# Will this change to a Trainium2 kernel pass its check?

The kernel runs 3 model parts in a row (ditl, mixerb, mamba370) on the 8 cores of one Trainium2 chip. It is written with Tile and Bass and kept as a source tree under src/, which a build step joins into one file. The check builds it, runs it in the instruction-level simulator with the race detector on, and compares the outputs with a reference. The source before the change passes.

## The change

~~~diff
--- a/src/ditl/attention.py
+++ b/src/ditl/attention.py
@@ -23,37 +23,34 @@
         a.exponentials(1)
         v.append(qkv.values(prog, sec, 3))
         a.ready = qkv.copy_values(prog, 1, v[3])
-        a.exped[2] = mod.rest(prog, sec, a.exped[2])
+        a.scores(4)
         a.values(0)
         a.values(1)
         a.scale("b")
+        a.exped[2] = mod.rest(prog, sec, a.exped[2])
+        a.turn("b")
+        a.scores(5)
         a.lent = own.turn(prog, sec, a.filled[1])
-        a.turn("b")
-        a.scores(4, 5, 6, 7)
+        a.scores(6, 7)
         a.rows(2)
+        idle.keep_warm(prog, sec, ST_BANKS[0], 1)
+        a.rows(3, dve)
         a.exponentials(2)
-        a.rows(3, dve)
-        idle.keep_warm(prog, sec, S_BANKS[0], 1)
         a.exponentials(3)
+        idle.keep_warm(prog, sec, S_BANKS[2], 1)
+        a.values(2)
+        a.values(3)
+        a.scale("a")
+        a.turn("a")
         queries = [a.queries(g) for g in range(4)]
         sec.hold(pe, *queries, *prog.both("kz"), sb("val"), sb("ident"), sb("neg_max"), *prog.both("probT"), sb("mixed"))
         sec.hold(act, *queries, *prog.both("probT"), *prog.banks.pairs)
         sec.hold(dve, sb("stat2"), sb("neg_max"), sb("val"), sb("mixed"), sb("qz_a1"), *prog.banks.pairs)
-def attend_rest(prog):
-    sb = prog.sb
-    with prog.section("attention_a") as sec:
-        a = Attention(prog, sec)
-        a.values(2)
-        a.values(3)
-        a.scale("a")
-        a.turn("a")
-        sec.hold(prog.pe, sb("val"), sb("ident"), *prog.both("probT"), sb("mixed"))
-        sec.hold(prog.dve, sb("stat2"), sb("mixed"), prog.banks.pair(O_BANKS[0] // 2))
 class Attention:
     def __init__(self, prog, sec):
         self.prog, self.sec = prog, sec
         self.max, self.filled, self.exped, self.valued = {}, {}, {}, {}
-        self.ready, self.tiles = None, 0
+        self.tiles = 0
     def queries(self, group):
         return self.prog.sb(f"qz_{'ba'[group // 2]}{group % 2}")
     def scores(self, *units):
@@ -92,7 +89,7 @@
     def values(self, group):
         prog, nc, sb, pe, head = self.prog, self.prog.nc, self.prog.sb, self.prog.pe, group % 2
         prob = sb(f"probT_{head}")
-        pe.after(self.exped.get(2 * group + 1), self.ready)
+        pe.after(self.exped[2 * group + 1], self.ready, self.sent if group == 2 else None)
         for i in range(2):
             out = prog.banks.f32(O_BANKS[i])[:, head * 66 : head * 66 + 65]
             for kt in range(4):
@@ -113,5 +110,6 @@
         for i in range(2):
             inst = nc.tensor.transpose(out[:, i, :], sb("mixed")[:, i, :], sb("ident")[:])
         dve.after(pe.up(inst))
-        self.sec.free(dve.up(nc.vector.tensor_copy(dest[:].rearrange("p (b r) t -> p b (r t)", b=2), out)), dest)
+        self.sent = dve.up(nc.vector.tensor_copy(dest[:].rearrange("p (b r) t -> p b (r t)", b=2), out))
+        self.sec.free(self.sent, dest)
 
--- a/src/ditl/loads.py
+++ b/src/ditl/loads.py
@@ -23,7 +23,7 @@
     down = ins["ditl_w_down"]
     mats = [matrix(sb(n), m, run=1024) for n, m in (("w_o", ins["ditl_w_o"][:, :]), ("w_up", ins["ditl_w_up"][:, :]),
                                                     ("w_dn_0", down[0:256, :]), ("w_dn_1", down[256:512, :]))]
-    return [(mod, parts)] + mats
+    return [(mod, parts)] + mats[:2], mats[2:]
 def sliced(prog):
     sb, ins, pid = prog.sb, prog.ins, prog.rank["pool"]
     own = [(sb("xo")[32 * i : 32 * i + 32, :], ins["ditl_x"][bass.ds(pid * 32 + 256 * i, 32), :]) for i in range(2)]
--- a/src/ditl/plan.py
+++ b/src/ditl/plan.py
@@ -11,15 +11,14 @@
 def attend(prog):
     attention.attend(prog)
     prog.exchange.gather("mod_b", prog.sb("mod_mine_b"))
-    prog.exchange.scatter("mix_b", prog.sb("mixT_b"))
+    for half in "ba":
+        prog.exchange.scatter("mix_" + half, prog.sb("mixT_" + half))
     mod.add_rest(prog)
     own.biases(prog)
 def project(prog):
     exchange, sb = prog.exchange, prog.sb
     proj.first(prog)
     exchange.gather("h2_b", sb("h2_b"))
-    attention.attend_rest(prog)
-    exchange.scatter("mix_a", sb("mixT_a"))
     proj.second(prog)
     for name in ("root_b", "h2_a", "root_a"):
         exchange.gather(name, sb(name))
--- a/src/ditl/proj.py
+++ b/src/ditl/proj.py
@@ -20,9 +20,9 @@
 def second(prog):
     sb, pe, dve = prog.sb, prog.pe, prog.dve
     with prog.section("proj_a") as sec:
+        done = attend_out(prog, sec, "a")
         rooted = deviation(prog, sec, sb("root_b"), range(FT), EPS, SQUARE_BANK)
         fold.scale(prog, sec)
-        done = attend_out(prog, sec, "a")
         rounded = residual(prog, sec, "a", done)
         fold.bias(prog, sec)
         centered = center(prog, sec, sb("h2_a"), sb("x1h_a"), SUM_BANK, rounded)
--- a/src/schedule.py
+++ b/src/schedule.py
@@ -62,7 +62,7 @@
         exchange.settle("sp", ["w_in", "w_om", "cd1", "cu1", "td1", "vec_b"])
         mamba.finish(prog)
 def load_ditl(prog):
-    prog.stream.run("loads_ditl", ditl_loads.rest(prog), after=prog.sb("mod_all_a"))
+    prog.stream.run("loads_ditl", ditl_loads.rest(prog)[0], after=prog.sb("mod_all_a"))
 def load_own(prog):
     vec = prog.sb("vec_b")
     prog.read_rank("pool")
@@ -71,7 +71,7 @@
 def load_down(prog):
     vec = prog.sb("vec_b")
     vectors = vector_rows(vec, mixerb_loads.vectors(prog.ins)) + mamba_loads.vectors(prog, vec)
-    loads = [(vec, vectors)] + mixerb_loads.rows(prog) + mixerb_loads.block(prog, 0, run=1024)[0:3]
+    loads = ditl_loads.rest(prog)[1] + [(vec, vectors)] + mixerb_loads.rows(prog) + mixerb_loads.block(prog, 0, run=1024)[0:3]
     prog.stream.run("loads_down", loads, after=prog.sb("h2_all_b"))
 def load_later(prog):
     loads = mixerb_loads.block(prog, 0)[3:] + mamba_loads.heads(prog) + mixerb_loads.block(prog, 1)[0:3]
~~~

## Review

The change moves values, scale and turn of attention half a into the first section, and moves the scatter of mix_a and the w_dn loads. What does the current src/ditl/attention.py do, line by line, before the change?

~~~text
$ cat -n src/ditl/attention.py | sed -n '1,80p'
1	from concourse import mybir
2	from src.common import idle
3	from src.ditl import mod, own, qkv
4	from src.ditl.config import HALF, ROW_AT
5	ALU, ACTF, BF16 = mybir.AluOpType, mybir.ActivationFunctionType, mybir.dt.bfloat16
6	X = mybir.AxisListType.X
7	UNITS = [(qt, head) for half in (1, 0) for head in (0, 1) for qt in (2 * half, 2 * half + 1)]
8	S_BANKS, ST_BANKS, O_BANKS = (0, 1, 2), (3, 4, 5), (6, 7)
9	TURN_AT = 512
10	def attend(prog):
11	    sb, pe, act, dve = prog.sb, prog.pe, prog.act, prog.dve
12	    with prog.section("attention") as sec:
13	        a = Attention(prog, sec)
14	        a.scores(0, 1, 2)
15	        v = [qkv.values(prog, sec, 0)]
16	        a.scores(3)
17	        a.rows(0)
18	        v.append(qkv.values(prog, sec, 1))
19	        a.exponentials(0)
20	        a.rows(1)
21	        v.append(qkv.values(prog, sec, 2))
22	        qkv.copy_values(prog, 0, v[1])
23	        a.exponentials(1)
24	        v.append(qkv.values(prog, sec, 3))
25	        a.ready = qkv.copy_values(prog, 1, v[3])
26	        a.exped[2] = mod.rest(prog, sec, a.exped[2])
27	        a.values(0)
28	        a.values(1)
29	        a.scale("b")
30	        a.lent = own.turn(prog, sec, a.filled[1])
31	        a.turn("b")
32	        a.scores(4, 5, 6, 7)
33	        a.rows(2)
34	        a.exponentials(2)
35	        a.rows(3, dve)
36	        idle.keep_warm(prog, sec, S_BANKS[0], 1)
37	        a.exponentials(3)
38	        queries = [a.queries(g) for g in range(4)]
39	        sec.hold(pe, *queries, *prog.both("kz"), sb("val"), sb("ident"), sb("neg_max"), *prog.both("probT"), sb("mixed"))
40	        sec.hold(act, *queries, *prog.both("probT"), *prog.banks.pairs)
41	        sec.hold(dve, sb("stat2"), sb("neg_max"), sb("val"), sb("mixed"), sb("qz_a1"), *prog.banks.pairs)
42	def attend_rest(prog):
43	    sb = prog.sb
44	    with prog.section("attention_a") as sec:
45	        a = Attention(prog, sec)
46	        a.values(2)
47	        a.values(3)
48	        a.scale("a")
49	        a.turn("a")
50	        sec.hold(prog.pe, sb("val"), sb("ident"), *prog.both("probT"), sb("mixed"))
51	        sec.hold(prog.dve, sb("stat2"), sb("mixed"), prog.banks.pair(O_BANKS[0] // 2))
52	class Attention:
53	    def __init__(self, prog, sec):
54	        self.prog, self.sec = prog, sec
55	        self.max, self.filled, self.exped, self.valued = {}, {}, {}, {}
56	        self.ready, self.tiles = None, 0
57	    def queries(self, group):
58	        return self.prog.sb(f"qz_{'ba'[group // 2]}{group % 2}")
59	    def scores(self, *units):
60	        prog, nc, sb, pe, dve = self.prog, self.prog.nc, self.prog.sb, self.prog.pe, self.prog.dve
61	        for u in units:
62	            (qt, head), out = UNITS[u], prog.banks.f32(S_BANKS[u % 3])
63	            pe.after(self.max.get(u - 3), self.filled.get((u - 3) // 2), self.lent if u == 6 else None)
64	            m = pe.up(nc.tensor.matmul(out, self.queries(u // 2)[:, qt % 2 * 128 : (qt % 2 + 1) * 128], sb(f"kz_{head}")[:], start=True, stop=True))
65	            dve.after(m)
66	            self.max[u] = dve.up(nc.vector.tensor_reduce(sb("neg_max")[:, u : u + 1], out, X, ALU.max, negate=True))
67	    def rows(self, group, lane=None):
68	        prog, nc, sb, pe, lane = self.prog, self.prog.nc, self.prog.sb, self.prog.pe, lane or self.prog.act
69	        at, bank = ROW_AT[group % 2], prog.banks.f32(S_BANKS[(2 * group + 1) % 3])
70	        pe.after(self.max[2 * group + 1])
71	        for i in range(2):
72	            u = 2 * group + i
73	            inst = nc.tensor.matmul(bank[at : at + 1, i * 128 : (i + 1) * 128], sb("neg_max")[:, u : u + 1], sb("ident")[:], start=True, stop=True)
74	        lane.after(pe.up(inst))
75	        dst, src = self.queries(group)[at : at + 1, :], bank[at : at + 1, 0:HALF]
76	        self.filled[group] = lane.up(nc.scalar.copy(dst, src) if lane is prog.act else nc.vector.tensor_copy(dst, src))
77	    def exponentials(self, group):
78	        prog, nc, sb, pe, act, head = self.prog, self.prog.nc, self.prog.sb, self.prog.pe, self.prog.act, group % 2
79	        prob = sb(f"probT_{head}")
80	        pe.after(self.filled[group])
~~~

What do the value, scale and turn steps of src/ditl/attention.py wait on, and which banks do they write?

~~~text
$ cat -n src/ditl/attention.py | sed -n '80,120p'
80	        pe.after(self.filled[group])
81	        for pair in range(2):
82	            n = self.tiles
83	            self.tiles += 1
84	            out = prog.banks.f32(ST_BANKS[n % 3])
85	            pe.after(self.exped.get(n - 3))
86	            for i in range(2):
87	                kt = 2 * pair + i
88	                inst = nc.tensor.matmul(out[:, i * HALF : (i + 1) * HALF], sb(f"kz_{head}")[:, kt * 128 : (kt + 1) * 128], self.queries(group)[:],
89	                                        start=True, stop=True)
90	            act.after(pe.up(inst), self.valued.get(group - 2))
91	            self.exped[n] = act.up(nc.scalar.activation(prob[:, 2 * pair : 2 * pair + 2, :].rearrange("p k q -> p (k q)"), out, ACTF.Exp))
92	    def values(self, group):
93	        prog, nc, sb, pe, head = self.prog, self.prog.nc, self.prog.sb, self.prog.pe, group % 2
94	        prob = sb(f"probT_{head}")
95	        pe.after(self.exped.get(2 * group + 1), self.ready)
96	        for i in range(2):
97	            out = prog.banks.f32(O_BANKS[i])[:, head * 66 : head * 66 + 65]
98	            for kt in range(4):
99	                inst = nc.tensor.matmul(out, prob[:, kt, i * 128 : (i + 1) * 128], sb("val")[:, kt, head, 0:65], start=kt == 0, stop=kt == 3)
100	        self.valued[group] = pe.up(inst)
101	    def scale(self, half):
102	        prog, nc, sb, dve = self.prog, self.prog.nc, self.prog.sb, self.prog.dve
103	        out = prog.banks.wide(O_BANKS[0] // 2, 132).rearrange("p b (h e) -> p b h e", h=2)
104	        inv = sb("stat2")[:].rearrange("p (b h) -> p b h", b=2)
105	        dve.after(self.valued[1 if half == "b" else 3])
106	        dve.after(dve.up(nc.vector.reciprocal(inv, out[:, :, :, 64])))
107	        self.scaled = dve.up(nc.vector.tensor_tensor(sb("mixed")[:].rearrange("p b (h e) -> p b h e", h=2), out[:, :, :, 0:64],
108	                                                     inv.unsqueeze(3).to_broadcast([128, 2, 2, 64]), ALU.mult))
109	    def turn(self, half):
110	        prog, nc, sb, pe, dve = self.prog, self.prog.nc, self.prog.sb, self.prog.pe, self.prog.dve
111	        dest, out = sb("mixT_" + half), prog.banks.pair(O_BANKS[0] // 2)[:].bitcast(BF16).rearrange("p (b c) -> p b c", b=2)[:, :, TURN_AT : TURN_AT + 128]
112	        pe.after(self.scaled)
113	        for i in range(2):
114	            inst = nc.tensor.transpose(out[:, i, :], sb("mixed")[:, i, :], sb("ident")[:])
115	        dve.after(pe.up(inst))
116	        self.sec.free(dve.up(nc.vector.tensor_copy(dest[:].rearrange("p (b r) t -> p b (r t)", b=2), out)), dest)
~~~

The lines showed attend_rest with values, scale and turn of half a in its own section, on banks 6 and 7, with mixed and mixT_a. In which order does src/schedule.py run the loads, the gathers and the compute, and what stands beside load_ditl and load_down?

~~~text
$ cat -n src/schedule.py | sed -n '1,80p'
1	from src.common import consts, idle
2	from src.common.loading import vector_rows
3	from src.common.program import Program
4	from src.ditl import ffn, finish, qkv
5	from src.ditl import loads as ditl_loads
6	from src.ditl import plan as ditl
7	from src.mamba370 import loads as mamba_loads
8	from src.mamba370 import plan as mamba
9	from src.mamba370 import setup as mamba_setup
10	from src.mixerb import fold, gains
11	from src.mixerb import loads as mixerb_loads
12	from src.mixerb import plan as mixer
13	from src.mixerb import sums as mixer_sums
14	def run(tc, ins, outs):
15	    prog = Program(tc, ins, outs)
16	    with tc.manual_schedule(), prog.exchange.open() as handle:
17	        prog.exchange.attach(handle)
18	        sb, exchange = prog.sb, prog.exchange
19	        prog.stream.run("loads_vectors", ditl_loads.vectors(prog), "act")
20	        prog.stream.run("loads_first", ditl_loads.first(prog))
21	        consts.first(prog)
22	        qkv.frame(prog)
23	        ditl.modulate(prog)
24	        load_own(prog)
25	        load_ditl(prog)
26	        ditl.begin(prog)
27	        ditl.attend(prog)
28	        ditl.project(prog)
29	        consts.later(prog)
30	        load_down(prog)
31	        ditl.feed_forward(prog)
32	        exchange.let_pass("y0_all_b")
33	        exchange.gather("y0_rest", sb("y0_b")[:, 6:8, :])
34	        load_later(prog)
35	        gains.spread(prog, 0)
36	        fold.scale(prog, 0)
37	        fold.add_up(prog, 0)
38	        mixer.mix(prog, 0, sb("y0_all_b"))
39	        mamba_setup.diagonals(prog)
40	        ffn.down(prog, "a", 0)
41	        gains.spread(prog, 1)
42	        mixer.add(prog, 0, "x2", sb("y0_b")[:, 0:6, :], sb("x2_own"))
43	        load_last(prog)
44	        fold.scale(prog, 1)
45	        ffn.down(prog, "a", 1)
46	        fold.add_up(prog, 1)
47	        exchange.let_pass("x2_all")
48	        exchange.scatter_parts("part_a")
49	        mixer.mix(prog, 1, sb("x2_all"))
50	        idle.table(prog, "exp")
51	        mamba_setup.fold_gain(prog)
52	        finish.finish(prog, "a")
53	        mixer.add(prog, 1, "y1", sb("x2_own")[:], sb("y1"))
54	        mamba.share_stats(prog)
55	        exchange.let_pass("y1_all")
56	        exchange.gather("y0_a", sb("y0_a"))
57	        mamba_setup.join(prog)
58	        finish.store(prog, "b")
59	        mamba.run(prog)
60	        mixer_sums.store(prog)
61	        finish.store(prog, "a")
62	        exchange.settle("sp", ["w_in", "w_om", "cd1", "cu1", "td1", "vec_b"])
63	        mamba.finish(prog)
64	def load_ditl(prog):
65	    prog.stream.run("loads_ditl", ditl_loads.rest(prog), after=prog.sb("mod_all_a"))
66	def load_own(prog):
67	    vec = prog.sb("vec_b")
68	    prog.read_rank("pool")
69	    loads = ditl_loads.sliced(prog) + [(vec, mamba_loads.own_taps(prog, vec))] + mixerb_loads.own(prog)
70	    prog.stream.run("loads_own", loads, "pool")
71	def load_down(prog):
72	    vec = prog.sb("vec_b")
73	    vectors = vector_rows(vec, mixerb_loads.vectors(prog.ins)) + mamba_loads.vectors(prog, vec)
74	    loads = [(vec, vectors)] + mixerb_loads.rows(prog) + mixerb_loads.block(prog, 0, run=1024)[0:3]
75	    prog.stream.run("loads_down", loads, after=prog.sb("h2_all_b"))
76	def load_later(prog):
77	    loads = mixerb_loads.block(prog, 0)[3:] + mamba_loads.heads(prog) + mixerb_loads.block(prog, 1)[0:3]
78	    prog.stream.run("loads_later", loads, after=prog.sb("y0_all_b"))
79	def load_last(prog):
80	    prog.read_rank("sp")
~~~

The schedule runs begin, attend, project, later constants, load_down, feed_forward. Hazards to settle: stream order, bank 3 and 5 use, and banks 6 and 7. Which files does src/ hold, so that the stream and the sections can be opened?

~~~text
$ wc -l src/*
     1 src/NAME
   206 src/build.py
    27 src/common/arena.py
    14 src/common/banks.py
    44 src/common/consts.py
     4 src/common/elementwise.py
    40 src/common/exchange.py
     7 src/common/idle.py
    39 src/common/lanes.py
    13 src/common/loading.py
   168 src/common/memory_map.py
    61 src/common/mlp.py
    24 src/common/norms.py
    34 src/common/own_norm.py
    28 src/common/program.py
    21 src/common/store.py
    28 src/common/stream.py
   116 src/ditl/attention.py
     9 src/ditl/config.py
    34 src/ditl/ffn.py
    27 src/ditl/finish.py
    28 src/ditl/fold.py
    35 src/ditl/loads.py
    59 src/ditl/mod.py
    38 src/ditl/norm1.py
    24 src/ditl/own.py
    33 src/ditl/plan.py
    67 src/ditl/proj.py
    79 src/ditl/qkv.py
     8 src/main.py
    15 src/mamba370/config.py
    19 src/mamba370/conv.py
    53 src/mamba370/decay.py
    31 src/mamba370/loads.py
    51 src/mamba370/mixing.py
    20 src/mamba370/norm.py
    54 src/mamba370/out.py
    61 src/mamba370/plan.py
    33 src/mamba370/proj.py
    38 src/mamba370/setup.py
    41 src/mixerb/channel_mix.py
    51 src/mixerb/channel_norm.py
    13 src/mixerb/config.py
    30 src/mixerb/fold.py
    14 src/mixerb/gains.py
    28 src/mixerb/loads.py
    11 src/mixerb/plan.py
    34 src/mixerb/sums.py
    52 src/mixerb/token_mix.py
    30 src/mixerb/token_norm.py
    82 src/schedule.py
  2077 total
~~~

The stream hazard is open. Which engine issues the loads in src/common/stream.py, and what does the after argument wait for?

~~~text
$ cat -n src/common/stream.py | sed -n '1,28p'
1	RING = {"sp": 5, "act": 4, "pool": 3}
2	class Queue:
3	    def __init__(self, tc, name, engine):
4	        self.engine = engine
5	        self.sems = [tc.alloc_semaphore(f"stream_{name}{i}") for i in range(RING[name])]
6	        self.paced = tc.alloc_semaphore(f"paced_{name}")
7	        self.issued, self.landed = 0, [0] * RING[name]
8	class Stream:
9	    def __init__(self, prog):
10	        self.prog = prog
11	        tc, nc = prog.tc, prog.nc
12	        self.queues = {n: Queue(tc, n, e) for n, e in (("sp", nc.sync), ("act", nc.scalar), ("pool", nc.gpsimd))}
13	    def run(self, name, loads, queue="sp", after=None):
14	        q, done = self.queues[queue], {}
15	        start = list(q.landed)
16	        with self.prog.tc.tile_critical(name=name, done=done):
17	            if after is not None:
18	                q.engine.keepalive_nop([q.engine.lower_ap(after[:])]).then_inc(q.paced, 1)
19	                done[(q.paced, 1)] = [after[:]]
20	            for tensor, pieces in loads:
21	                i = q.issued % len(q.sems)
22	                if q.landed[i] > start[i]:
23	                    q.engine.wait_ge(q.sems[i], q.landed[i] - start[i])
24	                for dst, src in pieces:
25	                    q.engine.dma_start(dst, src).then_inc(q.sems[i], 16)
26	                    q.landed[i] += 16
27	                done.setdefault((q.sems[i], q.landed[i] - start[i]), []).append(tensor[:])
28	                q.issued += 1
~~~

The section hazards are open. How do sections, hold, free, after and up work in src/common/lanes.py?

~~~text
$ cat -n src/common/lanes.py | sed -n '1,39p'
1	ENGINES = ("pe", "act", "dve", "pool")
2	class Lane:
3	    def __init__(self, tc, name, engine):
4	        self.name, self.eng, self.n = name, engine, 0
5	        self.sem = tc.alloc_semaphore("lane_" + name)
6	    def up(self, inst):
7	        inst.then_inc(self.sem, 1)
8	        self.n += 1
9	        return (self, self.n)
10	    def after(self, *marks):
11	        for m in marks:
12	            if m is not None:
13	                self.eng.wait_ge(m[0].sem, m[1])
14	class Section:
15	    def __init__(self, prog, name):
16	        self.prog, self.name, self.done, self.held = prog, name, {}, []
17	    def __enter__(self):
18	        for lane in self.prog.lanes:
19	            lane.n = 0
20	        self.guard = self.prog.tc.tile_critical(name=self.name, done=self.done)
21	        self.guard.__enter__()
22	        return self
23	    def free(self, mark, *tensors):
24	        self.done.setdefault((mark[0].sem, mark[1]), []).extend(t[:] for t in tensors)
25	    def hold(self, lane, *tensors):
26	        self.held.append((lane, tensors))
27	    def loaded(self, sem, count, *tensors):
28	        self.done.setdefault((sem, count), []).extend(t[:] for t in tensors)
29	    def __exit__(self, kind, value, trace):
30	        if kind is None:
31	            for lane, tensors in [h for h in self.held if h[0].n]:
32	                self.free((lane, lane.n), *tensors)
33	            for lane in self.prog.lanes:
34	                if lane.n:
35	                    self.done.setdefault((lane.sem, lane.n), [])
36	        return self.guard.__exit__(kind, value, trace)
37	def make_lanes(tc):
38	    nc = tc.nc
39	    return [Lane(tc, n, e) for n, e in zip(ENGINES, (nc.tensor, nc.scalar, nc.vector, nc.gpsimd))]
~~~

The moved rest of the modulation is an open hazard for the PSUM banks. Which banks, waits and tiles does src/ditl/mod.py use in rest, and what is returned?

~~~text
$ cat -n src/ditl/mod.py | sed -n '1,59p'
1	from concourse import mybir
2	from src.common import idle
3	ALU, X = mybir.AluOpType, mybir.AxisListType.X
4	BANK, COND_BANK = 6, 4
5	REST_BANK = 5
6	FIRST = {"a": 0, "b": 16}
7	def project(prog, sec):
8	    nc, sb, pe, act = prog.nc, prog.sb, prog.pe, prog.act
9	    w, cond, mine, ps = sb("w_mod_a"), sb("cond"), sb("mod_mine_a"), prog.banks.f32(BANK)
10	    idle.table(prog, "silu")
11	    row, col = sb("cond_in"), prog.banks.f32(COND_BANK)[:, 0:1]
12	    m = pe.up(nc.tensor.matmul(col, row[:], sb("ones_row")[0:1, 0:1], start=True, stop=True))
13	    sec.free(m, row, sb("ones_row"))
14	    act.after(m)
15	    m = act.up(nc.scalar.activation(cond[:], col, mybir.ActivationFunctionType.Silu))
16	    sec.free(m, prog.banks.pair(COND_BANK // 2))
17	    pe.after(m)
18	    for g in range(mine.shape[1]):
19	        inst = nc.tensor.matmul(ps[:, g : g + 1], w[:, g * 128 : (g + 1) * 128], cond[:], start=True, stop=True)
20	    m = pe.up(inst)
21	    sec.free(m, w, cond)
22	    act.after(m)
23	    m = act.up(nc.scalar.copy(mine[:], ps[:, 0 : mine.shape[1]]))
24	    sec.free(m, mine, prog.banks.pair(BANK // 2))
25	    idle.table(prog, "exp")
26	def rest(prog, sec, free):
27	    nc, sb = prog.nc, prog.sb
28	    prog.pe.after(free)
29	    w, cond, mine, ps = sb("w_mod_b"), sb("cond"), sb("mod_mine_b"), prog.banks.f32(REST_BANK)
30	    for g in range(mine.shape[1]):
31	        inst = nc.tensor.matmul(ps[:, g : g + 1], w[:, g * 128 : (g + 1) * 128], cond[:], start=True, stop=True)
32	    m = prog.pe.up(inst)
33	    sec.free(m, w, cond)
34	    prog.act.after(m)
35	    m = prog.act.up(nc.scalar.copy(mine[:], ps[:, 0 : mine.shape[1]]))
36	    sec.free(m, mine)
37	    return m
38	def add_up(prog, sec, part):
39	    nc, sb, dve = prog.nc, prog.sb, prog.dve
40	    every, first = sb("mod_all_" + part), FIRST[part]
41	    out = sb("mod")[:, first : first + every.shape[2]]
42	    dve.after(dve.up(nc.vector.tensor_reduce(out, every[:].rearrange("p r g -> p g r"), X, ALU.add)))
43	    m = dve.up(nc.vector.tensor_tensor(out, out, sb("col_m")[:, first : first + every.shape[2]], ALU.add))
44	    sec.free(m, every, sb("col_m"), sb("mod"))
45	    return m
46	def first(prog):
47	    with prog.section("mod_a") as sec:
48	        project(prog, sec)
49	def add_rest(prog):
50	    with prog.section("mod_sum") as sec:
51	        add_up(prog, sec, "b")
52	def add_ones(prog):
53	    nc, col, pool = prog.nc, prog.sb("col_m"), prog.pool
54	    with prog.section("mod_ones") as sec:
55	        for c in (1, 4):
56	            m = pool.up(nc.gpsimd.tensor_scalar(col[:, 8 * c : 8 * c + 8], col[:, 8 * c : 8 * c + 8], 1.0, None, ALU.add))
57	        sec.free(m, col)
58	def view(prog):
59	    return prog.sb("mod")[:].rearrange("p (c t) -> p c t", c=6)
~~~

The changed order in proj_a is open. What do first and second of src/ditl/proj.py wait on, and which banks do deviation and attend_out use?

~~~text
$ cat -n src/ditl/proj.py | sed -n '1,67p'
1	from concourse import mybir
2	from src.common import idle
3	from src.common.elementwise import along
4	from src.common.own_norm import center, deviation, squares
5	from src.ditl import fold
6	from src.ditl.config import EPS, FT, GATE1, OWN
7	from src.ditl.mod import view
8	ALU = mybir.AluOpType
9	BANKS = {"b": (0, 1), "a": (4, 6)}
10	SUM_BANK, SQUARE_BANK, WARM_BANK = 2, 3, 5
11	def first(prog):
12	    sb, pe, dve = prog.sb, prog.pe, prog.dve
13	    with prog.section("proj_b") as sec:
14	        rounded = residual(prog, sec, "b", attend_out(prog, sec, "b"))
15	        idle.keep_warm(prog, sec, WARM_BANK, 1)
16	        squares(prog, sec, sb("h2_b")[:], center(prog, sec, sb("h2_b"), sb("x1h_b"), SUM_BANK, rounded))
17	        complete(prog, sec, "b")
18	        sec.hold(pe, sb("w_o"), sb("mix_all_b"), sb("b_o_row"), sb("ones_row"))
19	        sec.hold(dve, sb("mod"), sb("xoT"))
20	def second(prog):
21	    sb, pe, dve = prog.sb, prog.pe, prog.dve
22	    with prog.section("proj_a") as sec:
23	        rooted = deviation(prog, sec, sb("root_b"), range(FT), EPS, SQUARE_BANK)
24	        fold.scale(prog, sec)
25	        done = attend_out(prog, sec, "a")
26	        rounded = residual(prog, sec, "a", done)
27	        fold.bias(prog, sec)
28	        centered = center(prog, sec, sb("h2_a"), sb("x1h_a"), SUM_BANK, rounded)
29	        squared = squares(prog, sec, sb("h2_a")[:], centered)
30	        complete(prog, sec, "a")
31	        idle.keep_warm(prog, sec, WARM_BANK, 2)
32	        deviation(prog, sec, sb("root_a"), range(FT), EPS, SQUARE_BANK, squared, rooted)
33	        idle.keep_warm(prog, sec, WARM_BANK, 6)
34	        sec.hold(pe, sb("w_o"), sb("mix_all_a"), sb("b_o_row"), sb("ones_row"))
35	        sec.hold(dve, sb("mod"), sb("xoT"))
36	def attend_out(prog, sec, half):
37	    nc, pe, w, mix = prog.nc, prog.pe, prog.sb("w_o"), prog.sb("mix_all_" + half)
38	    bias, ones = prog.sb("b_o_row"), prog.sb("ones_row")[0:1, 0:OWN]
39	    for i in range(FT):
40	        out = prog.banks.f32(BANKS[half][i // 4])[:, i % 4 * OWN : (i % 4 + 1) * OWN]
41	        nc.tensor.matmul(out, bias[:, i * 128 : (i + 1) * 128], ones, start=i % 4 == 0, stop=False, skip_group_check=True)
42	    done = []
43	    for b in range(2):
44	        out = prog.banks.f32(BANKS[half][b])
45	        for ft in range(4):
46	            for s in range(FT):
47	                f = (4 * b + ft) * 128
48	                inst = nc.tensor.matmul(out[:, ft * OWN : (ft + 1) * OWN], w[:, s, f : f + 128], mix[:, s, :],
49	                                        start=False, stop=s == FT - 1, skip_group_check=True)
50	        done.append(pe.up(inst))
51	    return done
52	def own_of(half):
53	    return slice(OWN, 2 * OWN) if half == "b" else slice(0, OWN)
54	def residual(prog, sec, half, done):
55	    nc, sb, dve, mod = prog.nc, prog.sb, prog.dve, view(prog)
56	    x1, x1h = sb("x1_" + half), sb("x1h_" + half)
57	    for b in range(2):
58	        tiles = slice(4 * b, 4 * b + 4)
59	        att = prog.banks.f32(BANKS[half][b])[:, 0:128].rearrange("p (f t) -> p f t", f=4)
60	        dve.after(done[b])
61	        dve.after(dve.up(nc.vector.tensor_tensor(x1[:, tiles, :], att, along(mod[:, GATE1, tiles], OWN), ALU.mult)))
62	        rounded = dve.up(nc.vector.tensor_tensor(x1h[:, tiles, :], x1[:, tiles, :], sb("xoT")[:, tiles, own_of(half)], ALU.add))
63	    sec.hold(dve, *(prog.banks.pair(b // 2) for b in BANKS[half]))
64	    return rounded
65	def complete(prog, sec, half):
66	    x1, dve = prog.sb("x1_" + half), prog.dve
67	    sec.free(dve.up(prog.nc.vector.tensor_tensor(x1[:], x1[:], prog.sb("xoT")[:, :, own_of(half)], ALU.add)), x1)
~~~

The place of the turn of the own rows relative to the scores moved. Which bank does src/ditl/own.py write and what does turn wait on?

~~~text
$ cat -n src/ditl/own.py | sed -n '1,24p'
1	from concourse import mybir
2	from src.ditl.mod import view
3	from src.ditl.config import B_DN, FT, GATE2, SHIFT2
4	ALU = mybir.AluOpType
5	BANK = 0
6	def turn(prog, sec, free):
7	    nc, sb, pe, act = prog.nc, prog.sb, prog.pe, prog.act
8	    xo, xoT, bank = sb("xo"), sb("xoT"), prog.banks.b16(BANK)
9	    pe.after(free)
10	    for ft in range(FT):
11	        inst = nc.tensor.transpose(bank[:, ft * 64 : (ft + 1) * 64], xo[:, ft * 128 : (ft + 1) * 128], sb("ident")[0:64, 0:64])
12	    m = pe.up(inst)
13	    sec.free(m, xo)
14	    act.after(m)
15	    copied = act.up(nc.scalar.copy(xoT[:].rearrange("p f t -> p (f t)"), bank[:, 0:512]))
16	    sec.free(copied, xoT)
17	    return copied
18	def biases(prog):
19	    nc, sb, pool = prog.nc, prog.sb, prog.pool
20	    mod, col, gated = view(prog), sb("col_a"), sb("gated")
21	    with prog.section("own_biases") as sec:
22	        nc.gpsimd.tensor_copy(sb("shift2")[:], mod[:, SHIFT2, :])
23	        m = pool.up(nc.gpsimd.tensor_tensor(gated[:], mod[:, GATE2, :], col[:, B_DN : B_DN + 8], ALU.mult))
24	        sec.free(m, sb("mod"), col, gated, sb("shift2"))
~~~

The proj lines showed deviation on SQUARE_BANK 3 with root_b, then center on bank 2. Which waits do deviation, center and squares make in src/common/own_norm.py?

~~~text
$ cat -n src/common/own_norm.py | sed -n '1,34p'
1	from concourse import mybir
2	from src.common.elementwise import across
3	from src.common.norms import inverse_root
4	ALU = mybir.AluOpType
5	N = 32
6	def feature_sum(prog, sec, out, tiles, *ready):
7	    nc, pe = prog.nc, prog.pe
8	    pe.after(*ready)
9	    for i, tile in enumerate(tiles):
10	        inst = nc.tensor.matmul(out, prog.sb("ones")[:], tile, start=i == 0, stop=i == len(tiles) - 1)
11	    sec.hold(pe, prog.sb("ones"))
12	    return pe.up(inst)
13	def center(prog, sec, out, x, bank, ready=None):
14	    nc, dve, tiles = prog.nc, prog.dve, x.shape[1]
15	    total = prog.banks.f32(bank)[:, 0:N]
16	    m = feature_sum(prog, sec, total, [x[:, f, :] for f in range(tiles)], ready)
17	    dve.after(m)
18	    m = dve.up(nc.vector.scalar_tensor_tensor(out[:], across(total, tiles), -1.0 / (128 * tiles), x[:], ALU.mult, ALU.add))
19	    sec.free(m, x)
20	    sec.free(m, out)
21	    sec.hold(dve, prog.banks.pair(bank // 2))
22	    return m
23	def squares(prog, sec, x, *ready):
24	    prog.dve.after(*ready)
25	    sec.hold(prog.dve, prog.sb("sq"))
26	    return prog.dve.up(prog.nc.vector.tensor_tensor(prog.sb("sq")[:, 0 : x.shape[1], :], x, x, ALU.mult))
27	def deviation(prog, sec, root, source, eps, bank, *ready):
28	    sq, total = prog.sb("sq"), prog.banks.f32(bank)[:, 0:N]
29	    m = feature_sum(prog, sec, total, [sq[:, f, :] for f in source], *ready)
30	    m = inverse_root(prog, root[:], total, eps, m, scale=1.0 / (128 * len(source)))
31	    sec.free(m, root)
32	    sec.hold(prog.pe, sq)
33	    sec.hold(prog.act, prog.sb("eps"), prog.banks.pair(bank // 2))
34	    return m
~~~

The keep_warm places moved to banks 3 and 2. What does keep_warm of src/common/idle.py write, and with which wait?

~~~text
$ cat -n src/common/idle.py | sed -n '1,7p'
1	SETS = {"silu": "silu_and_others", "exp": "natural_log_exp_and_others", "gelu": "gelu_apprx_tanh_and_others"}
2	def table(prog, name):
3	    prog.nc.scalar.preload_act_table_set(SETS[name])
4	def keep_warm(prog, sec, bank, n):
5	    for _ in range(n):
6	        inst = prog.nc.tensor.matmul(prog.banks.f32(bank), prog.sb("zeros")[:, 0:128], prog.sb("zeros")[:], start=True, stop=True)
7	    sec.free(prog.pe.up(inst), prog.sb("zeros"), prog.banks.pair(bank // 2))
~~~

keep_warm writes the whole bank. The w_dn tiles move to a later load; in which section does src/ditl/ffn.py first read them, and with which holds?

~~~text
$ cat -n src/ditl/ffn.py | sed -n '1,34p'
1	from concourse import mybir
2	from src.common import idle
3	from src.common.mlp import down_parts, rows_of, up_gelu
4	from src.common.elementwise import along
5	from src.ditl.config import FT, OWN
6	ALU = mybir.AluOpType
7	UP_BANKS, DOWN = (0, 1, 2, 3), ((4, (0, 1)), (5, (2, 3)), (6, (4, 5)), (7, (6, 7)))
8	def both(prog, half):
9	    with prog.section("ffn_" + half) as sec:
10	        _down(prog, sec, half, _up(prog, sec, half))
11	def up(prog, half):
12	    with prog.section("ffn_up_" + half) as sec:
13	        _up(prog, sec, half)
14	def down(prog, half, step):
15	    with prog.section(f"ffn_down_{half}{step}") as sec:
16	        _down(prog, sec, half, None, DOWN[2 * step : 2 * step + 2])
17	def _up(prog, sec, half):
18	    sb, h2, hid, root = prog.sb, prog.sb("h2_all_" + half), prog.sb("hid_" + half), prog.sb("root_all_" + half)
19	    idle.table(prog, "gelu")
20	    made = up_gelu(prog, sec, sb("w_up2"), [h2[:, :, ft, :] for ft in range(FT)], hid, sb("b_up")[:], UP_BANKS,
21	                   scale=(root[:].rearrange("p r t -> p (r t)"), sb("pre")))
22	    sec.hold(prog.act, hid, sb("b_up"), sb("pre"))
23	    sec.hold(prog.dve, root, sb("pre"))
24	    sec.hold(prog.pe, h2)
25	    return made
26	def _down(prog, sec, half, made, groups=DOWN):
27	    nc, sb, pool = prog.nc, prog.sb, prog.pool
28	    hid, x1 = sb("hid_" + half), sb("x1_" + half)
29	    w = prog.both("w_dn")
30	    down_parts(prog, sec, rows_of(w[0]) + rows_of(w[1]), hid, prog.both("part_" + half), made, groups)
31	    sec.hold(prog.pe, *w)
32	    if groups[-1] == DOWN[-1]:
33	        m = pool.up(nc.gpsimd.tensor_tensor(x1[:], x1[:], along(sb("gated")[:], OWN), ALU.add))
34	        sec.free(m, x1, sb("gated"))
~~~

Ring capacity stays open and is weighed as unlikely to fail. Does the changed kernel pass?

## Verdict

1. The change puts the second attention half into the first section, sends mix_a before proj_b, starts proj_a with attend_out, and loads w_dn in loads_down.
2. Banks 6 and 7: the section border ordered half b before half a. Now values(2) waits self.sent, the copy of turn("b"), which follows the scale of half b. scale("a") waits valued[3], later on PE than the transposes that read mixed.
3. Score banks: scores(4) waits max[1] and filled[0]; scores(5) waits max[2] and filled[1]; scores(6) waits the own-row copy through lent.
4. Banks 3 to 5: keep_warm on bank 3 follows values(1), which waited exped[3]. mod.rest waits the old exped[2], and the sixth score tile waits its returned copy. keep_warm on bank 2 follows the PE wait for filled[2].
5. rows(3) on DVE waits PE behind max[7]; exponentials(3) waits filled[3]. No cycle was found.
6. mixT_b and mixT_a: both copies are listed by free.
7. proj_a: attend_out uses banks 4 and 6, deviation 3, center 2. squares waits centered, behind the first deviation on PE.
8. loads_down waits when its five-semaphore ring wraps, and ffn_b waits for w_dn at its accesses.
9. Open: remote-send ring capacity with three adjacent sends was not read; it likely holds, since three gathers also stand together after proj_a.

Forecast: passes.

## The check

~~~text
tile_stack_ditl_mixerb_mamba370.py: 49 modules, 1918 lines
Relative error of output 0 in the simulator: 2.399e-03
Relative error of output 1 in the simulator: 4.913e-03
Relative error of output 2 in the simulator: 6.450e-03
1 passed
~~~

## What the pass rests on

The changed kernel passed, with relative errors up to 6.450e-03. The wait through self.sent looks redundant, since exponentials(3) on PE waits filled[3] from DVE. The lent wait has no such stand-in. Does scores(6) race with the own-row copy without lent?

The change puts scores(6, 7) right behind own.turn on PE. own.turn transposes xo into bank 0, and ACT then copies that bank into xoT. Unit 6 also writes bank 0, and the lent mark makes PE wait for that copy. The other marks of unit 6, max[3] and filled[1], were reached before the transposes began, so they say nothing of the copy. Without lent, PE can overwrite bank 0 while ACT still has to read it, an unordered write and read of the same PSUM bytes.

~~~diff
--- a/src/ditl/attention.py
+++ b/src/ditl/attention.py
@@ -57,7 +57,7 @@
         prog, nc, sb, pe, dve = self.prog, self.prog.nc, self.prog.sb, self.prog.pe, self.prog.dve
         for u in units:
             (qt, head), out = UNITS[u], prog.banks.f32(S_BANKS[u % 3])
-            pe.after(self.max.get(u - 3), self.filled.get((u - 3) // 2), self.lent if u == 6 else None)
+            pe.after(self.max.get(u - 3), self.filled.get((u - 3) // 2))
             m = pe.up(nc.tensor.matmul(out, self.queries(u // 2)[:, qt % 2 * 128 : (qt % 2 + 1) * 128], sb(f"kz_{head}")[:], start=True, stop=True))
             dve.after(m)
             self.max[u] = dve.up(nc.vector.tensor_reduce(sb("neg_max")[:, u : u + 1], out, X, ALU.max, negate=True))
~~~

Data race: the race detector should report a RaceCondition on PSUM pair 0, between the ACT copy of own.turn that reads bank 0 and the PE matmul of scores(6) that writes it.

~~~text
tile_stack_ditl_mixerb_mamba370.py: 49 modules, 1918 lines
E   concourse.bass_interp.WorkerRaceCondition: Worker process crashed during simulation: 1 (exit code 1), 2 (exit code 1), 3 (exit code 1), 4 (exit code 1), 5 (exit code 1), 6 (exit code 1), 7 (exit code 1), 8 (exit code 1)
E   Worker 1 raised bass_rust.PsumBankConflict: PSUM bank conflict (core 0): Activation READ(pair0) and the earlier PE WRITE(pair0) both use PSUM bank 0, partitions 0-31, and nothing orders them: the earlier instruction is PE instruction #191 and engine Activation is only synchronized with PE instructions through #190. Two engines may not access one 2048-byte PSUM bank within the same 32-partition quadrant at the same time, reads included and whether or not their bytes overlap (here partitions 0-127 on PE and 0-127 on Activation): the bank is one single-ported RAM per partition and the hardware does not arbitrate. On trn2 the NEFF runs to completion and NRT reports TRAINIUM_NC_ERROR_TYPE_PSUM_COLLISION (NRT_EXEC_COMPLETED_WITH_ERR, code 1004), a colliding read can return corrupted data and a colliding Activation or DVE write is mostly dropped; measured for every pairing of a PE write, an Activation read or write and a DVE read or write in one block, clean across quadrants and across banks. Order the two with a semaphore wait, or put them on different banks. (neuron-cc's scheduler fen
E   Prior Instruction I-758 :  PE Matmult wait:S[lane_act]>=28 out=[dt.float32@pair0_set:[[1024, 128], [1, 512]]] in=[dt.bfloat16@timed_kernel/kz_1_165_set:[[512, 128], [1, 512]], dt.bfloat16@timed_kernel/qz_a1_163_set:[[256, 128], [1, 128]]] start_tensor_calc=True stop_tensor_calc=True tile_size=(128, 128) tile_position=(0, 0)  update:S[lane_pe]++1 layer=timed_kernel
E   Current Instruction I-755 : ACT TensorCopy wait:S[lane_pe]>=30 out=[dt.float32@timed_kernel/xoT_171_set:[[512, 128], [1, 512]]] in=[dt.bfloat16@pair0_set:[[2048, 128], [1, 512]]]  update:S[lane_act]++1 layer=timed_kernel
E   Prior WRITE AP: PhysicalAccessPattern(ap=[[1024, 128], [1, 512]], offset=0, dtype=dt.float32, dynamic_ap_info=None, memref='pair0', memsetref='pair0_set', shape_register=None, bass_ap=None)
E   Current READ AP: PhysicalAccessPattern(ap=[[2048, 128], [1, 512]], offset=0, dtype=dt.bfloat16, dynamic_ap_info=None, memref='pair0', memsetref='pair0_set', shape_register=None, bass_ap=None)
E   Prior Instruction Traceback:
E     File "test_sim_stack_ditl_mixerb_mamba370.py", line 1161, in test_tile_stack_ditl_mixerb_mamba370
E       _rtest()
E     File "test_sim_stack_ditl_mixerb_mamba370.py", line 867, in test_tile_stack_ditl_mixerb_mamba370
E       _ret = tile_stack_ditl_mixerb_mamba370_kernel(tc, ins, outs)
E     File "src/main.py:8, in tile_stack_ditl_mixerb_mamba370_kernel
E       schedule__run(tc, ins, outs)
E     File "src/schedule.py:27, in schedule__run
E       ditl_plan__attend(prog)
E     File "src/ditl/plan.py:12, in ditl_plan__attend
E       ditl_attention__attend(prog)
E     File "src/ditl/attention.py:34, in ditl_attention__attend
E       a.scores(6, 7)
E     File "src/ditl/attention.py:61, in scores
E       m = pe.up(nc.tensor.matmul(out, self.queries(u // 2)[:, qt % 2 * 128 : (qt % 2 + 1) * 128], sb(f"kz_{head}")[:], start=True, stop=True))
E   Current Instruction Traceback:
E     File "test_sim_stack_ditl_mixerb_mamba370.py", line 1161, in test_tile_stack_ditl_mixerb_mamba370
E       _rtest()
E     File "test_sim_stack_ditl_mixerb_mamba370.py", line 867, in test_tile_stack_ditl_mixerb_mamba370
E       _ret = tile_stack_ditl_mixerb_mamba370_kernel(tc, ins, outs)
E     File "src/main.py:8, in tile_stack_ditl_mixerb_mamba370_kernel
E       schedule__run(tc, ins, outs)
E     File "src/schedule.py:27, in schedule__run
E       ditl_plan__attend(prog)
E     File "src/ditl/plan.py:12, in ditl_plan__attend
E       ditl_attention__attend(prog)
E     File "src/ditl/attention.py:33, in ditl_attention__attend
E       a.lent = ditl_own__turn(prog, sec, a.filled[1])
E     File "src/ditl/own.py:15, in ditl_own__turn
E       copied = act.up(nc.scalar.copy(xoT[:].rearrange("p f t -> p (f t)"), bank[:, 0:512]))
E   (The other workers' errors are in this exception's `raised`, and on stderr.)
1 failed
~~~

## Why

In src/ditl/attention.py the changed order puts scores(6, 7) directly behind own.turn. There PE transposes xo into PSUM bank 0 and ACT copies it into xoT; unit 6 then writes bank 0 again, and the mark lent makes PE wait for that copy. With only that wait removed, Worker 1 stopped with a PsumBankConflict between the matmul at attention.py line 61 and the ACT copy at own.py line 15, both on pair0. The runs do not isolate self.sent, the new place of mod.rest or the later w_dn loads. The forecast slipped in the error name: it expected RaceCondition, but PsumBankConflict was raised. In both passing versions unit 6 waited for the xoT copy before it reused bank 0, and the version without that wait failed although the waits on max[3] and filled[1] remained.

Read before the verdict: src/ditl/attention.py:1-80, src/ditl/attention.py:80-120, src/schedule.py:1-80, src/common/stream.py:1-28, src/common/lanes.py:1-39, src/ditl/mod.py:1-59, src/ditl/proj.py:1-67, src/ditl/own.py:1-24, src/common/own_norm.py:1-34, src/common/idle.py:1-7, src/ditl/ffn.py:1-34.
